# Will this change to a Trainium2 kernel pass its check?

The kernel runs 4 model parts in a row (lintf, samvit, mingru, tinystar) on the 8 cores of one Trainium2 chip. It is written with Tile and Bass and kept as a source tree under src/, which a build step joins into one file. The check builds it, runs it in the instruction-level simulator with the race detector on, and compares the outputs with a reference. The source before the change passes.

## The change

~~~diff
--- a/src/common/exchange.py
+++ b/src/common/exchange.py
@@ -30,15 +30,17 @@
     return _broadcast(p, name, every, mine, ready, repeat="R p f -> S p R f")
 def scatter(p, name, out, mine, ready, pattern="R p S f -> S p R f", **sizes):
     return _broadcast(p, name, out, mine, ready, rearrange=pattern, sizes=sizes or None)
-def swap(p, name, theirs, mine, ready):
-    arrived, sent = _semaphores(p, name)
+def swap(p, *sends):
+    ends = [_semaphores(p, name) for name, *_ in sends]
     pool = p.nc.gpsimd
     for arm in pool.switch_core_id(n=CORES_PER_NODE):
         peer = get_cc_xor_peer_info(arm.logical, 4)
-        pool.wait_ge(ready.sem, ready.count)
-        pool.remote_dma(theirs, mine, remote_sem=arrived, local_sem=sent, pid=peer.peer_pid, routing_id=peer.peer_routing_id, dma_engine_mask=peer.peer_dma_mask)
+        for (arrived, sent), (_, theirs, mine, ready) in zip(ends, sends):
+            for m in flat(ready):
+                pool.wait_ge(m.sem, m.count)
+            pool.remote_dma(theirs, mine, remote_sem=arrived, local_sem=sent, pid=peer.peer_pid, routing_id=peer.peer_routing_id, dma_engine_mask=peer.peer_dma_mask)
     n = bin(peer.peer_dma_mask).count("1")
-    return _track(p, arrived, n, theirs, sent, n, mine)
+    return [_track(p, arrived, n, theirs, sent, n, mine) for (arrived, sent), (_, theirs, mine, _) in zip(ends, sends)]
 def to_first(p, name, pieces, ready):
     arrived, sent = _semaphores(p, name)
     pool = p.nc.gpsimd
@@ -49,12 +51,12 @@
         for m in flat(ready):
             pool.wait_ge(m.sem, m.count)
         for gathered, mine in pieces:
-            pool.remote_dma(gathered[rank], mine, remote_sem=arrived, local_sem=sent, pid=first.pnc, routing_id=first.rid, dma_engine_mask=mask)
+            pool.remote_dma(gathered[rank], mine(rank), remote_sem=arrived, local_sem=sent, pid=first.pnc, routing_id=first.rid, dma_engine_mask=mask)
         own = len(pieces) * bin(mask).count("1")
         if rank:
             pool.nop().then_inc(arrived, len(pieces) * TO_FIRST)
         if own < len(pieces) * 16:
             pool.nop().then_inc(sent, len(pieces) * 16 - own)
     for gathered, mine in pieces:
-        p.foreign += [(arrived, len(pieces) * TO_FIRST, gathered), (sent, len(pieces) * 16, mine)]
+        p.foreign += [(arrived, len(pieces) * TO_FIRST, gathered), (sent, len(pieces) * 16, mine(0))]
 
--- a/src/common/slots.py
+++ b/src/common/slots.py
@@ -2,7 +2,8 @@
 from src.common.isa import BF16
 PLAN = pack("recv", 0, ("l_attend", "t_sum"), [
     ("l.states", (128, 8, 260), BF16),
-    ("l.pair", (128, 2, 512), BF16),
+    ("l.h2far", (128, 512), BF16),
+    ("l.qfar", (128, 2, 512), BF16),
     ("s.other", (128, 384), BF16),
     ("s.halves", (128, 768), BF16),
     ("m.pieces", (128, 8, 160), BF16),
--- a/src/lintf/loads.py
+++ b/src/lintf/loads.py
@@ -18,6 +18,6 @@
     ups = [Batch(f"l.up{k}", [(t("l.up")[:, k, :], up[:, k, :])]) for k in range(4)]
     vec = wide_loads([i(n) for n in C.WIDE_M], t("l.wide_m")) + tall_loads([i("b_mup")], t("l.tall"))
     out += [Batch("l.vec", vec), Batch("l.rows2", rows[3:]), *ups]
-    out += [Batch(f"l.down{c}", pieces(t("l.down"), down, 8 * c, 8 * c + 8, 4)) for c in range(2)]
+    out += [Batch(f"l.down{c}", pieces(t("l.down"), down, 4 * c, 4 * c + 4, 1)) for c in range(2)]
     return out
 
--- a/src/lintf/mix.py
+++ b/src/lintf/mix.py
@@ -17,7 +17,7 @@
 def residual(p):
     t = p.t
     parts = [(t("l.wide_m"), FOUR), (t("l.tall"), [slice(0, 128)])]
-    columns(p, t("l.cols")[:, 8:32], parts, 0, p.stream.mark("l.vec"), p.act)
+    columns(p, t("l.cols")[:, 8:24], parts, 0, p.stream.mark("l.vec"), p.act)
     bias = bias_row(p, t("l.rows"), C.ROW_O, ALL, 128)
     return chain(p, p.bank[RESIDUAL].ap, [(t("ident"), t("l.x")), bias], [p.bank[RESIDUAL].free, p.stream.mark("l.rows2")], part="first")
 def summed(p, states):
--- a/src/lintf/mlp.py
+++ b/src/lintf/mlp.py
@@ -1,5 +1,7 @@
+from concourse import bass
+from src.common import exchange
 from src.common.gelu import up_gelu
-from src.common.isa import FN
+from src.common.isa import ALU, FN
 from src.common.mm import bias_row, chain
 from src.common.norm import centred, statistics
 from src.common.turn import bf16, scaled, turn
@@ -7,13 +9,14 @@
 from src.common.warm import spin
 from src.lintf import config as C
 from src.lintf.mix import ALL, RESIDUAL
+PARTS = (4, 5)
 def norm(p, x1, gap):
     t, cols, bank = p.t, p.t("l.cols"), p.bank[RESIDUAL]
     root = statistics(p, bank.ap, [ALL], t("stat"), t("mean"), t("root")[:, 0:1], C.EPS, x1)
     p.act.engine.preload_act_table(FN.Gelu_apprx_tanh)
     gap()
-    spin(p, 4, 2, after=p.steps[0])
-    spin(p, 4, 2, after=p.steps[1])
+    spin(p, 6, 2, after=p.steps[0])
+    spin(p, 6, 2, after=p.steps[1])
     xn = centred(p, t("l.xn"), bank.ap, t("mean"), t("root")[:, 0:1], root)
     bank.free = xn
     low, high = turn(p, t("l.xn"), (4, 5), (FOUR[0:2], FOUR[2:4]), xn)
@@ -25,15 +28,34 @@
                        C.column(cols, C.NORM_M, k, C.GAIN), C.column(cols, C.NORM_M, k, C.BIAS), turned)
         p.bank[b].free = m
         marks.append(m)
-    spin(p, 6, 3, after=high)
-    return marks
-def stage(p, x1, gap):
+    return marks, high
+def stage(p, x1, gap, side_pe, side):
     t, bank = p.t, p.bank[RESIDUAL]
-    spin(p, 4, 2)
-    h2 = norm(p, x1, gap)
-    hid = up_gelu(p, t("l.hid"), t("l.h2T"), t("l.up"), t("l.cols"), C.BIAS_UP, (0, 1, 2, 3), h2, [p.stream.mark("l.up0", "l.up1", "l.up2", "l.up3")] * 4, plain=True)
-    steps = [(t("l.hid")[:, j, :], t("l.down")[:, j, :], hid[j], p.stream.mark(f"l.down{j // 8}")) for j in range(16)]
-    m = chain(p, bank.ap, [bias_row(p, t("l.rows"), C.ROW_DOWN, ALL, 128)] + steps, bank.free, part="next")
-    bank.free = p.dve.after(m).tensor_copy(t("l.pair")[:, 1, :], bank.ap)
-    return bank.free
+    spin(p, 6, 2)
+    h2, high = norm(p, x1, gap)
+    (far,) = exchange.swap(p, ("h2", t("l.h2far"), t("l.h2T").rearrange("p k r -> p (k r)"), h2))
+    p.stream.through("s.wk", after=far.here)
+    m = chain(p, bank.ap, [bias_row(p, t("l.rows"), C.ROW_DOWN, ALL, 128)], bank.free, part="next")
+    bank.free = x1 = p.act.after(m).copy(t("l.x1z")[:, 0, :], bank.ap)
+    spin(p, 6, 2, after=high)
+    landed = [p.stream.mark("l.up0", "l.up1", "l.up2", "l.up3")] * 2
+    up = lambda slot, xT, ring, ready: up_gelu(p, t("l.hid")[:, slot, :, :], xT, t("l.up"), t("l.cols"), C.BIAS_UP, ring, ready, landed, plain=True)
+    own = up(0, t("l.h2T"), (0, 1), h2)
+    other = up(1, t("l.h2far").rearrange("p (k r) -> p k r", k=4), (2, 3), far.there)
+    shares = []
+    for c in range(2):
+        slot_pe, slot = (1 - side_pe, 1 - side) if c == 0 else (side_pe, side)
+        part = p.bank[PARTS[c]]
+        hid = lambda j: t("l.hid")[:, bass.ds(slot_pe, 1), j, :].rearrange("p a r -> p (a r)")
+        steps = [(hid(j), t("l.down")[:, j, :], own[j], other[j], p.stream.mark(f"l.down{j // 4}")) for j in range(8)]
+        m = chain(p, part.ap, steps, part.free)
+        residual = t("l.x1z")[:, bass.ds(slot, 1), :].rearrange("p a n -> p (a n)")
+        part.free = p.dve.after(m, x1, p.empty).tensor_tensor(t("l.q")[:, c, :], part.ap, residual, ALU.add)
+        shares.append(part.free)
+    rows, rest = exchange.swap(p, *[(name, t("l.qfar")[:, c, :], t("l.q")[:, c, :], shares[c]) for c, name in enumerate(("rows", "rest"))])
+    p.stream.through("s.up2", after=rows.here)
+    return [rows.there, shares[0]], [rest.there, shares[1]]
+def output(p, c, ready):
+    t = p.t
+    return p.dve.after(ready).tensor_tensor(t("l.y")[:, c : c + 1, :], t("l.q")[:, c : c + 1, :], t("l.qfar")[:, c : c + 1, :], ALU.add)
 
--- a/src/lintf/plan.py
+++ b/src/lintf/plan.py
@@ -1,22 +1,27 @@
 from src.common.arena import pack
 from src.common.isa import BF16, F32
-A, M = "l_attend", "l_mlp"
+A, M, SAMVIT = "l_attend", "l_mlp", "s_mlp"
 PLAN = [
     *pack("const", 1024, (A, M), [
         ("l.wide_a", (2, 512), BF16),
-        ("l.tall", (16, 128), BF16),
-        ("l.cols", (128, 32), F32),
+        ("l.wide_m", (2, 512), BF16),
+        ("l.tall", (8, 128), BF16),
+        ("l.cols", (128, 24), F32),
         ("l.rows", (5, 512), BF16),
     ]),
-    *pack("recv", 16640, (A, M), [("l.wide_m", (2, 512), BF16)]),
     *pack("w1", 0, (A, M), [
         ("l.wk", (128, 4, 512), BF16),
         ("l.wv", (128, 4, 512), BF16),
         ("l.wq", (128, 4, 512), BF16),
         ("l.wo", (128, 4, 512), BF16),
-        ("l.up", (128, 4, 2048), BF16),
-        ("l.down", (128, 16, 512), BF16),
+        ("l.up", (128, 4, 1024), BF16),
+        ("l.down", (128, 8, 512), BF16),
     ]),
+    *pack("w1", 32768, (M, SAMVIT), [
+        ("l.q", (128, 2, 512), BF16),
+        ("l.y", (128, 2, 512), BF16),
+    ]),
+    *pack("w1", 36864, (A, M), [("l.x1z", (128, 2, 512), F32)]),
     *pack("act", 0, (A, M), [
         ("l.x", (128, 512), BF16),
         ("l.xn", (128, 512), BF16),
@@ -32,7 +37,7 @@
         ("l.mix", (128, 8, 64), BF16),
         ("l.mT", (128, 4, 128), BF16),
         ("l.h2T", (128, 4, 128), BF16),
-        ("l.hid", (128, 16, 128), BF16),
+        ("l.hid", (128, 2, 8, 128), BF16),
     ]),
 ]
 
--- a/src/main.py
+++ b/src/main.py
@@ -1,7 +1,7 @@
 from src import schedule
 ALL = ("core_a", "core_b", "hbm")
 def input_shard_spec():
-    spec = {"lintf_x": (ALL, None)}
+    spec = {"lintf_x": (ALL, None), "lintf_w_mup": (None, "core_a"), "lintf_b_mup": ("core_a",), "lintf_w_mdown": ("core_a", None)}
     for n in ("w_q", "w_k", "w_v", "w_up"):
         spec["samvit_" + n] = (None, "core_a")
     for n in ("b_q", "b_k", "b_v", "b_up"):
--- a/src/mingru/plan.py
+++ b/src/mingru/plan.py
@@ -16,7 +16,7 @@
         ("m.wf", (128, 4, 128), BF16),
         ("m.wo", (128, 8, 512), BF16),
     ]),
-    *pack("w1", 0, ("s_attend", M), [
+    *pack("w1", 0, ("m_scan", M), [
         ("m.gate", (128, 4, 1536), BF16),
         ("m.up", (128, 4, 1536), BF16),
         ("m.down", (128, 12, 512), BF16),
--- a/src/samvit/attend.py
+++ b/src/samvit/attend.py
@@ -1,4 +1,3 @@
-from concourse import bass
 from src.common.isa import ALU, FN
 from src.common.mm import bias_row, chain, cols_by, rows_by
 from src.common.norm import centred, roots, statistics
@@ -9,7 +8,8 @@
 EVEN, ODD = 5, 6
 Q_BANKS, K_BANKS = (2, 3, 7), (0, 1, 2)
 def empty(p):
-    m = p.pool.memset(p.t("s.hank")[32:64, :, :], 0.0)
+    m = p.pool.memset(p.t("l.x1z")[:, 1, :], 0.0)
+    m = p.pool.after(m).memset(p.t("s.hank")[32:64, :, :], 0.0)
     p.empty = p.pool.after(m).memset(p.t("s.hank")[64:128, :, :], 0.0)
 def ahead(p):
     parts = [(p.t("s.wide"), JOINED), (p.t("s.wide"), SIX), (p.t("s.tall"), [slice(0, 128)]), (p.t("s.bias"), hidden(12))]
@@ -22,12 +22,11 @@
     t, bank = p.t, p.bank[(EVEN, ODD)[par]]
     steps = [(t("flip")[:, c : c + 128], t("s.hank")[:, par::2, c : c + 128]) for c in range(0, 128, 32)]
     chain(p, bank.ap[:, 0:384], steps, [bank.free, p.empty, p.stream.mark("s.hank")], part="first")
-def norm(p, side, rows):
+def norm(p, rows):
     t, cols = p.t, p.t("s.cols")
-    x = t("l.pair")[:, bass.ds(side, 1), :]
+    x = t("l.y")[:, 0:1, :]
     root = statistics(p, x, [(slice(None), c) for c in C.CHUNKS], t("stat"), t("mean"), t("root")[:, 0:1], C.EPS, rows)
     xn = centred(p, t("s.xn")[:, 0:512].rearrange("p (a f) -> p a f", a=1), x, t("mean"), t("root")[:, 0:1], root)
-    p.dve.tensor_copy(t("s.x"), x)
     spin(p, 4, 2, after=rows)
     spin(p, 4, 2, after=p.steps[0])
     turned = turn(p, t("s.xn")[:, 0:512], (1, 0), (REPEATED[4:6], REPEATED[0:4]), xn)[::-1]
@@ -55,6 +54,6 @@
     v = p.dve.after(v).tensor_copy(t("s.v"), vb.ap[:, 0:384].rearrange("p (h f) -> p h f", h=6))
     vb.free = v
     return [q, k], v
-def stage(p, side, rows):
-    return project(p, norm(p, side, rows))
+def stage(p, rows):
+    return project(p, norm(p, rows))
 
--- a/src/samvit/mlp.py
+++ b/src/samvit/mlp.py
@@ -10,7 +10,7 @@
 def halves(p, pair):
     return [p.pairs[pair][:, 0, :], p.pairs[pair][:, 1, 0:256]]
 def early(p, mT):
-    t, x = p.t, p.t("s.x").rearrange("p a f -> p (a f)")
+    t, x = p.t, p.t("l.y")[:, 0, :]
     for c, out in enumerate(halves(p, RESIDUAL)):
         cols = C.COLS[c]
         steps = [(t("ident"), x[:, C.CHUNKS[c]]), bias_row(p, t("s.rows"), C.ROW_O, cols, 128)]
--- a/src/samvit/plan.py
+++ b/src/samvit/plan.py
@@ -21,7 +21,6 @@
     ]),
     *pack("w4", 18432, (FIRST, A), [("s.hank", (128, 6, 224), BF16)]),
     *pack("act", 0, (A, M), [
-        ("s.x", (128, 1, 512), BF16),
         ("s.xn", (128, 768), BF16),
         ("s.mT", (128, 3, 128), BF16),
     ]),
--- a/src/schedule.py
+++ b/src/schedule.py
@@ -39,7 +39,7 @@
         p = Program(tc, ins, outs, PLAN, stack)
         t, nc = p.t, p.nc
         p.stream.add(l_loads.batches(p))
-        side = nc.vector.snap(nc.vector.partition_id() // 4)
+        side, side_pe = (e.snap(e.partition_id() // 4) for e in (nc.vector, nc.tensor))
         p.gathered = slots.gathered(p)
         with p.section("stack"):
             p.stream.through("l.rows2")
@@ -52,22 +52,21 @@
             states = exchange.gather(p, "states", t("l.states"), t("l.mine").rearrange("p j f -> p (j f)"), mine)
             s_attend.empty(p)
             p.stream.unpark("s.vec", "s.rows")
-            p.stream.through("s.wq", after=states.here)
-            y = l_mlp.stage(p, l_mix.stage(p, k, states), gap=lambda: s_attend.ahead(p))
+            p.stream.through("l.down1", after=states.here)
+            rows, rest = l_mlp.stage(p, l_mix.stage(p, k, states), lambda: s_attend.ahead(p), side_pe, side)
             s_attend.prepare(p)
             s_attend.position_bias(p, 0)
             s_attend.position_bias(p, 1)
             warm.spin(p, 0, 1)
-            rows = exchange.swap(p, "rows", t("l.pair")[:, 0, :], t("l.pair")[:, 1, :], y)
-            p.stream.through("s.up2", after=rows.here)
-            qk, v = s_attend.stage(p, side, [y, rows.there])
+            qk, v = s_attend.stage(p, l_mlp.output(p, 0, rows))
+            y0 = l_mlp.output(p, 1, rest)
             folds = m_windows.prepare(p)
             mT = s_scores.stage(p, qk, v)
-            heads = exchange.swap(p, "heads", t("s.other"), t("s.mT").rearrange("p j r -> p (j r)"), mT)
+            (heads,) = exchange.swap(p, ("heads", t("s.other"), t("s.mT").rearrange("p j r -> p (j r)"), mT))
             p.stream.through("m.wo1", after=heads.here)
             s_mlp.early(p, mT)
             part = s_mlp.stage(p, heads)
-            exchange.to_first(p, "y0", [(slots.by_rank(p.gathered["y0"]), t("l.pair")[:, 1, :])], None)
+            exchange.to_first(p, "y0", [(slots.by_rank(p.gathered["y0"]), lambda rank: t("l.y")[:, 1 - rank // 4, :])], y0)
             halves = exchange.scatter(p, "halves", t("s.halves"), t("s.part"), part, "R (m S j) c -> S (R m j) c", m=4, j=4)
             p.stream.through("m.gate1", after=halves.here)
             ready = m_windows.ahead(p)
@@ -93,7 +92,8 @@
             t_query.prepare(p, pieces.here)
             q, k, v = t_query.stage(p, y2)
             y2 = m_mlp.output(p)
-            exchange.to_first(p, "y1y2", [(slots.by_fours(p.gathered["y1"]), t("m.y1")), (slots.by_fours(p.gathered["y2"]), t("m.y2"))], [y1, y2])
+            outs = [(slots.by_fours(p.gathered[name]), lambda rank, name=name: t("m." + name)) for name in ("y1", "y2")]
+            exchange.to_first(p, "y1y2", outs, [y1, y2])
             mT = t_attend.stage(p, q, k, v)
             h2 = t_mlp.project(p, mT)
             h2s = exchange.gather(p, "h2s", t("t.h2s"), t("t.h2T").rearrange("p k r -> p (k r)"), h2)
--- a/src/tinystar/plan.py
+++ b/src/tinystar/plan.py
@@ -20,7 +20,7 @@
         ("t.vn", (128, 12, 6, 64), BF16),
     ]),
     *pack("w4", 18432, ("s_mlp", A), [("t.kT", (128, 12, 3, 128), BF16)]),
-    *pack("w1", 36864, ("s_attend", A), [
+    *pack("w1", 36864, ("m_scan", A), [
         ("t.wq", (128, 6, 768), BF16),
         ("t.wk", (128, 6, 2, 64), BF16),
         ("t.wv", (128, 6, 64), BF16),
~~~

## Review

The diff moves the rows swap of src/schedule.py into l_mlp.stage, which also gains the swaps h2 and rest, puts loads through l.down1 after the states gather, and moves wk and up2 behind the new swaps. Which sections, stream calls and exchanges stand around those hunks in src/schedule.py, and in what order?

~~~text
$ cat -n src/schedule.py | sed -n '28,107p'
28	PLAN = [*consts.PLAN, *slots.PLAN, *l_plan.PLAN, *s_plan.PLAN, *m_plan.PLAN, *t_plan.PLAN]
29	def fill(p, core):
30	    s_small, first, second = s_loads.batches(p, core)
31	    m_small, own, gate, up, down = m_loads.batches(p)
32	    t_small, keys, values, t_first, t_late = t_loads.batches(p, core)
33	    for small in (s_small, m_small, t_small):
34	        p.stream.park(small)
35	    for batches in (first, second, own[:3], keys, own[3:], gate, up, down, t_first, values, t_late):
36	        p.stream.add(batches)
37	def run(tc, ins, outs):
38	    with ExitStack() as stack, tc.manual_schedule():
39	        p = Program(tc, ins, outs, PLAN, stack)
40	        t, nc = p.t, p.nc
41	        p.stream.add(l_loads.batches(p))
42	        side = nc.vector.snap(nc.vector.partition_id() // 4)
43	        p.gathered = slots.gathered(p)
44	        with p.section("stack"):
45	            p.stream.through("l.rows2")
46	            core = nc.sync.partition_id()
47	            fill(p, core)
48	            norm.roots(p)
49	            consts.make(p)
50	            nc.gpsimd.remote_dma_hostgen_rebase()
51	            k, mine = l_attend.stage(p)
52	            states = exchange.gather(p, "states", t("l.states"), t("l.mine").rearrange("p j f -> p (j f)"), mine)
53	            s_attend.empty(p)
54	            p.stream.unpark("s.vec", "s.rows")
55	            p.stream.through("s.wq", after=states.here)
56	            y = l_mlp.stage(p, l_mix.stage(p, k, states), gap=lambda: s_attend.ahead(p))
57	            s_attend.prepare(p)
58	            s_attend.position_bias(p, 0)
59	            s_attend.position_bias(p, 1)
60	            warm.spin(p, 0, 1)
61	            rows = exchange.swap(p, "rows", t("l.pair")[:, 0, :], t("l.pair")[:, 1, :], y)
62	            p.stream.through("s.up2", after=rows.here)
63	            qk, v = s_attend.stage(p, side, [y, rows.there])
64	            folds = m_windows.prepare(p)
65	            mT = s_scores.stage(p, qk, v)
66	            heads = exchange.swap(p, "heads", t("s.other"), t("s.mT").rearrange("p j r -> p (j r)"), mT)
67	            p.stream.through("m.wo1", after=heads.here)
68	            s_mlp.early(p, mT)
69	            part = s_mlp.stage(p, heads)
70	            exchange.to_first(p, "y0", [(slots.by_rank(p.gathered["y0"]), t("l.pair")[:, 1, :])], None)
71	            halves = exchange.scatter(p, "halves", t("s.halves"), t("s.part"), part, "R (m S j) c -> S (R m j) c", m=4, j=4)
72	            p.stream.through("m.gate1", after=halves.here)
73	            ready = m_windows.ahead(p)
74	            doubled = t_keys.double(p)
75	            t_keys.turn(p, range(0, 5), (6, 7, 4, 5), doubled)
76	            piece = m_windows.stage(p, folds, ready, halves.there)
77	            p.act.engine.preload_act_table(FN.Silu)
78	            pieces = exchange.gather(p, "pieces", t("m.pieces"), t("m.piece").rearrange("p k r -> p (k r)"), piece)
79	            p.stream.through("m.up1", after=pieces.here)
80	            y1 = m_windows.rows(p)
81	            t_query.ahead(p)
82	            p.dve.after(p.stream.mark("t.vec")).tensor_scalar(t("t.eighth"), t("t.rows")[0:2, :], 0.125, None, ALU.mult)
83	            t_keys.turn(p, range(5, 8), (4, 5, 6, 7), doubled)
84	            warm.spin(p, 1, 4)
85	            g = m_scan.stage(p, pieces, ready)
86	            norm.roots(p)
87	            trail = exchange.scatter(p, "trail", t("m.gT"), t("m.g"), g)
88	            p.stream.through("t.vn", after=trail.here)
89	            m_mlp.early(p, y1)
90	            t_keys.turn(p, range(8, 12), (3, 4, 5, 6), doubled)
91	            warm.spin(p, 1, 3)
92	            y2 = m_mlp.stage(p, trail)
93	            t_query.prepare(p, pieces.here)
94	            q, k, v = t_query.stage(p, y2)
95	            y2 = m_mlp.output(p)
96	            exchange.to_first(p, "y1y2", [(slots.by_fours(p.gathered["y1"]), t("m.y1")), (slots.by_fours(p.gathered["y2"]), t("m.y2"))], [y1, y2])
97	            mT = t_attend.stage(p, q, k, v)
98	            h2 = t_mlp.project(p, mT)
99	            h2s = exchange.gather(p, "h2s", t("t.h2s"), t("t.h2T").rearrange("p k r -> p (k r)"), h2)
100	            for name in ("y1", "y2"):
101	                p.foreign.append((h2s.here.sem, h2s.here.count, p.gathered[name]))
102	            t_mlp.rows(p)
103	            warm.spin(p, 6, 6)
104	            part = t_mlp.stage(p, h2s)
105	            shares = exchange.scatter(p, "shares", t("t.shares"), t("t.part"), part, "R p (S c) -> S p R c")
106	            exchange.gather(p, "all", t("t.all"), t("t.y"), t_total.stage(p, shares))
107	        with tc.If(core == 0):
~~~

src/schedule.py:52-63 shows the sends and stream calls in order; the section around them opens at line 44. The diff's swap rests on _semaphores and _track. Which semaphores does src/common/exchange.py take per name, and how are their counts, waits and foreign entries formed?

~~~text
$ cat -n src/common/exchange.py | sed -n '1,62p'
1	from concourse.libnrt import CoreAddress, get_dma_mask_from_physical, logical_to_physical_core_id
2	from concourse.replica_groups import get_cc_xor_peer_info
3	from src.common.isa import GROUP
4	from src.common.lanes import Mark
5	CORES_PER_NODE = 128
6	TO_FIRST = 4 * 16 + 4 * 8
7	class Sent:
8	    def __init__(self, here, there):
9	        self.here, self.there = here, there
10	def _semaphores(p, name):
11	    return [p.tc.alloc_semaphore(f"{name}_{end}", fresh=True) for end in ("in", "out")]
12	def _track(p, arrived, n, dst, sent, m, src):
13	    p.foreign += [(arrived, n, dst), (sent, m, src)]
14	    return Sent(Mark(sent, m), Mark(arrived, n))
15	def flat(marks):
16	    if isinstance(marks, (list, tuple)):
17	        return [m for part in marks for m in flat(part)]
18	    return [] if marks is None else [marks]
19	def _broadcast(p, name, dst, src, ready, **how):
20	    arrived, sent = _semaphores(p, name)
21	    pool, last = p.nc.gpsimd, flat(ready)
22	    p.pool.after(last[:-1])
23	    if not p.entered:
24	        how["bir_kernel_barrier"], p.entered = GROUP, True
25	    trigger = pool.remote_dma_broadcast_einops(dst, src, remote_sem=arrived, local_sem=sent, **how)
26	    if last:
27	        trigger.wait_op(last[-1].sem, last[-1].count, "sem-ge")
28	    return _track(p, arrived, trigger.ins.remote_sem_inc(), dst, sent, pool.remote_dma_broadcast_local_sem_inc, src)
29	def gather(p, name, every, mine, ready):
30	    return _broadcast(p, name, every, mine, ready, repeat="R p f -> S p R f")
31	def scatter(p, name, out, mine, ready, pattern="R p S f -> S p R f", **sizes):
32	    return _broadcast(p, name, out, mine, ready, rearrange=pattern, sizes=sizes or None)
33	def swap(p, name, theirs, mine, ready):
34	    arrived, sent = _semaphores(p, name)
35	    pool = p.nc.gpsimd
36	    for arm in pool.switch_core_id(n=CORES_PER_NODE):
37	        peer = get_cc_xor_peer_info(arm.logical, 4)
38	        pool.wait_ge(ready.sem, ready.count)
39	        pool.remote_dma(theirs, mine, remote_sem=arrived, local_sem=sent, pid=peer.peer_pid, routing_id=peer.peer_routing_id, dma_engine_mask=peer.peer_dma_mask)
40	    n = bin(peer.peer_dma_mask).count("1")
41	    return _track(p, arrived, n, theirs, sent, n, mine)
42	def to_first(p, name, pieces, ready):
43	    arrived, sent = _semaphores(p, name)
44	    pool = p.nc.gpsimd
45	    for arm in pool.switch_core_id(n=CORES_PER_NODE):
46	        rank = arm.logical % 8
47	        here, there = (logical_to_physical_core_id(k) for k in (arm.logical, arm.logical - rank))
48	        first, mask = CoreAddress.from_physical(there), get_dma_mask_from_physical(here, there)
49	        for m in flat(ready):
50	            pool.wait_ge(m.sem, m.count)
51	        for gathered, mine in pieces:
52	            pool.remote_dma(gathered[rank], mine, remote_sem=arrived, local_sem=sent, pid=first.pnc, routing_id=first.rid, dma_engine_mask=mask)
53	        own = len(pieces) * bin(mask).count("1")
54	        if rank:
55	            pool.nop().then_inc(arrived, len(pieces) * TO_FIRST)
56	        if own < len(pieces) * 16:
57	            pool.nop().then_inc(sent, len(pieces) * 16 - own)
58	    for gathered, mine in pieces:
59	        p.foreign += [(arrived, len(pieces) * TO_FIRST, gathered), (sent, len(pieces) * 16, mine)]
~~~

src/common/exchange.py:10-14 showed one fresh in and out semaphore per name and a foreign entry for each end of a swap; lines 58-59 do so for to_first. The file imports Mark from src/common/lanes.py. How does that file place waits, keep marks and count steps on each engine?

~~~text
$ cat -n src/common/lanes.py | sed -n '1,75p'
1	EPOCH = [0]
2	class Mark:
3	    def __init__(self, sem, count):
4	        self.sem, self.count, self.epoch = sem, count, EPOCH[0]
5	class Quiet:
6	    def __init__(self, lane):
7	        self.lane = lane
8	    def __getattr__(self, op):
9	        return lambda *args, **how: self.lane.issue(op, False, args, how)
10	class Lane:
11	    def __init__(self, name, engine, sem):
12	        self.name, self.engine, self.sem = name, engine, sem
13	        self.quiet = Quiet(self)
14	        self.begin()
15	    def begin(self):
16	        self.count, self.covered, self.seen, self.touched = 0, True, {}, {}
17	    def after(self, *marks):
18	        for m in marks:
19	            if isinstance(m, (list, tuple)):
20	                self.after(*m)
21	            elif m is not None and m.epoch == EPOCH[0] and self.seen.get(id(m.sem), 0) < m.count:
22	                self.engine.wait_ge(m.sem, m.count)
23	                self.seen[id(m.sem)] = m.count
24	        return self
25	    def issue(self, op, marked, args, how):
26	        for a in (*args, *how.values()):
27	            tensor = getattr(a, "tensor", None)
28	            if tensor is not None and tensor.name not in self.touched:
29	                self.touched[tensor.name] = a
30	        inst = getattr(self.engine, op)(*args, **how)
31	        self.covered = marked
32	        if not marked:
33	            return None
34	        inst.then_inc(self.sem, 1)
35	        self.count += 1
36	        return Mark(self.sem, self.count)
37	    def __getattr__(self, op):
38	        return lambda *args, **how: self.issue(op, True, args, how)
~~~

src/common/lanes.py:17-36 showed that after emits a wait only for marks of the current epoch above the count seen, and issue records the first access per tensor in touched. Which lines of src/ use foreign, touched, epoch or section, and where are park, through and Program defined?

~~~text
$ grep -rnE 'foreign|touched|EPOCH|class |\.section\(|def (through|park|unpark|mark|add|pack|section)|l\.pair|"l_mlp"|m_scan|"s_mlp"|"s_attend"' src
src/tinystar/plan.py:5:    *pack("const", 4608, ("s_attend", S), [
src/tinystar/plan.py:22:    *pack("w4", 18432, ("s_mlp", A), [("t.kT", (128, 12, 3, 128), BF16)]),
src/tinystar/plan.py:23:    *pack("w1", 36864, ("s_attend", A), [
src/tinystar/plan.py:28:    *pack("w2", 20480, ("m_scan", S), [
src/samvit/plan.py:3:FIRST, A, M = "l_attend", "s_attend", "s_mlp"
src/samvit/attend.py:27:    x = t("l.pair")[:, bass.ds(side, 1), :]
src/schedule.py:14:from src.mingru import scan as m_scan
src/schedule.py:44:        with p.section("stack"):
src/schedule.py:61:            rows = exchange.swap(p, "rows", t("l.pair")[:, 0, :], t("l.pair")[:, 1, :], y)
src/schedule.py:70:            exchange.to_first(p, "y0", [(slots.by_rank(p.gathered["y0"]), t("l.pair")[:, 1, :])], None)
src/schedule.py:85:            g = m_scan.stage(p, pieces, ready)
src/schedule.py:101:                p.foreign.append((h2s.here.sem, h2s.here.count, p.gathered[name]))
src/common/slots.py:5:    ("l.pair", (128, 2, 512), BF16),
src/common/arena.py:3:STAGES = ("l_attend", "l_mlp", "s_attend", "s_mlp", "m_scan", "m_gates", "m_mlp", "t_attend", "t_mlp", "t_sum")
src/common/arena.py:18:def pack(region, start, span, items):
src/common/arena.py:34:class Arena:
src/common/stream.py:6:class Batch:
src/common/stream.py:9:class Stream:
src/common/stream.py:17:    def add(self, batches):
src/common/stream.py:19:    def through(self, name, after=None):
src/common/stream.py:26:    def park(self, batches):
src/common/stream.py:28:    def unpark(self, *names):
src/common/stream.py:56:    def mark(self, *names):
src/common/lanes.py:1:EPOCH = [0]
src/common/lanes.py:2:class Mark:
src/common/lanes.py:4:        self.sem, self.count, self.epoch = sem, count, EPOCH[0]
src/common/lanes.py:5:class Quiet:
src/common/lanes.py:10:class Lane:
src/common/lanes.py:16:        self.count, self.covered, self.seen, self.touched = 0, True, {}, {}
src/common/lanes.py:21:            elif m is not None and m.epoch == EPOCH[0] and self.seen.get(id(m.sem), 0) < m.count:
src/common/lanes.py:28:            if tensor is not None and tensor.name not in self.touched:
src/common/lanes.py:29:                self.touched[tensor.name] = a
src/common/exchange.py:7:class Sent:
src/common/exchange.py:13:    p.foreign += [(arrived, n, dst), (sent, m, src)]
src/common/exchange.py:59:        p.foreign += [(arrived, len(pieces) * TO_FIRST, gathered), (sent, len(pieces) * 16, mine)]
src/common/program.py:3:from src.common.lanes import EPOCH, Lane
src/common/program.py:5:class Bank:
src/common/program.py:8:class Program:
src/common/program.py:25:    def section(self, name):
src/common/program.py:27:        EPOCH[0] += 1
(50 lines in all)
~~~

src/common/arena.py:3 puts s_mlp before m_scan in STAGES; the listing showed Program at src/common/program.py:8 and Stream at src/common/stream.py:9. By what rule does src/common/arena.py give bytes to l.q, l.y, l.x1z, l.qfar and reject overlaps, and is a tile's span more than a check?

~~~text
$ cat -n src/common/arena.py | sed -n '1,75p'
1	from concourse import mybir
2	from src.common.isa import BF16, F32
3	STAGES = ("l_attend", "l_mlp", "s_attend", "s_mlp", "m_scan", "m_gates", "m_mlp", "t_attend", "t_mlp", "t_sum")
4	SIZES = {
5	    "const": 19968,
6	    "w1": 49152,
7	    "w2": 61440,
8	    "w3": 11264,
9	    "w4": 27648,
10	    "recv": 17664,
11	    "act": 22528,
12	}
13	START = {}
14	for _name, _size in SIZES.items():
15	    START[_name] = sum(SIZES[k] for k in START)
16	TOTAL = sum(SIZES.values())
17	WIDTH = {BF16: 2, F32: 4}
18	def pack(region, start, span, items):
19	    out, at = [], start
20	    for name, shape, dtype in items:
21	        free = WIDTH[dtype]
22	        for n in shape[1:]:
23	            free *= n
24	        out.append((name, START[region] + at, free, shape, dtype, (STAGES.index(span[0]), STAGES.index(span[1]))))
25	        at += (free + 31) // 32 * 32
26	    assert at <= SIZES[region], f"{region}: {at} bytes packed, {SIZES[region]} in the region"
27	    return out
28	def check(plan):
29	    assert len({p[0] for p in plan}) == len(plan), "two tensors of one name"
30	    for i, (a, at, n, _, _, span) in enumerate(plan):
31	        for b, bt, m, _, _, other in plan[:i]:
32	            if at < bt + m and bt < at + n and span[0] <= other[1] and other[0] <= span[1]:
33	                raise AssertionError(f"{a} and {b} share bytes in one stage")
34	class Arena:
35	    def __init__(self, tc, plan, stack):
36	        check(plan)
37	        nc = self.nc = tc.nc
38	        base = (nc.sbuf_base + 63) // 64 * 64
39	        pad = base - nc.sbuf_base
40	        stack.enter_context(nc.sbuf_tensor("arena", [128, TOTAL + pad], mybir.dt.uint8))
41	        self.plan = {p[0]: p for p in plan}
42	        self.base, self.placed = base, {}
43	        self.pairs = [stack.enter_context(nc.psum_tensor(f"pair{i}", [128, 2, 512], F32)) for i in range(4)]
44	    def ap(self, name):
45	        if name not in self.placed:
46	            _, at, _, shape, dtype, _ = self.plan[name]
47	            self.placed[name] = self.nc.alloc_sbuf_tensor_at(name, list(shape), dtype, offset=self.base + at)
48	        t = self.placed[name]
49	        return t[tuple(slice(None) for _ in shape_of(t))]
50	def shape_of(t):
51	    return t.shape
~~~

The earlier listing placed section, park, through, unpark and mark in src/common/stream.py and program.py. Which queue issues each batch, what does after gate, and do later loads inherit that gate?

~~~text
$ cat -n src/common/stream.py | sed -n '1,75p'
1	from src.common.isa import F32
2	from src.common.lanes import Mark
3	RING = 32
4	IN_FLIGHT = 4_000_000
5	LARGE = 60_000
6	class Batch:
7	    def __init__(self, name, loads, queue="sync"):
8	        self.name, self.loads, self.queue = name, loads, queue
9	class Stream:
10	    def __init__(self, program):
11	        self.nc = program.nc
12	        self.ring = [program.tc.alloc_semaphore(f"load{i}") for i in range(RING)]
13	        self.order, self.issued, self.parked = [], 0, {}
14	        self.begin()
15	    def begin(self):
16	        self.count, self.live, self.done, self.flying = [0] * RING, {}, [], []
17	    def add(self, batches):
18	        self.order += batches
19	    def through(self, name, after=None):
20	        self.hold(after)
21	        while True:
22	            batch = self.order.pop(0)
23	            self.issue(batch)
24	            if batch.name == name:
25	                return
26	    def park(self, batches):
27	        self.parked |= {b.name: b for b in batches}
28	    def unpark(self, *names):
29	        for name in names:
30	            self.issue(self.parked.pop(name))
31	    def hold(self, mark):
32	        if mark is not None:
33	            self.nc.sync.wait_ge(mark.sem, mark.count)
34	    def issue(self, batch):
35	        large = size_of(batch.loads[0][0]) >= LARGE
36	        groups = [[load] for load in batch.loads] if large else [batch.loads]
37	        self.live[batch.name] = [self.load(group, getattr(self.nc, batch.queue)) for group in groups]
38	    def load(self, loads, engine):
39	        slot = self.issued % RING
40	        self.issued += 1
41	        if self.count[slot]:
42	            engine.wait_ge(self.ring[slot], self.count[slot])
43	        self.count[slot] += 16 * len(loads)
44	        mark = Mark(self.ring[slot], self.count[slot])
45	        if engine is self.nc.sync:
46	            self.make_room(sum(size_of(dst) for dst, _ in loads), mark)
47	        for dst, src in loads:
48	            engine.dma_start(out=dst, in_=src).then_inc(self.ring[slot], 16)
49	        self.done += [(mark, dst) for dst, _ in loads]
50	        return mark
51	    def make_room(self, size, mark):
52	        while self.flying and sum(n for n, _ in self.flying) + size > IN_FLIGHT:
53	            _, oldest = self.flying.pop(0)
54	            self.nc.sync.wait_ge(oldest.sem, oldest.count)
55	        self.flying.append((size, mark))
56	    def mark(self, *names):
57	        return [self.live.get(n) for n in names]
58	    def finish(self, done):
59	        for mark, ap in self.done:
60	            t = ap.tensor
61	            done.setdefault((mark.sem, mark.count), []).append(t[tuple(slice(None) for _ in t.shape)])
62	def size_of(ap):
63	    n = 4 if ap.dtype == F32 else 2
64	    for k in ap.shape:
65	        n *= k
66	    return n
~~~

The listing of foreign and EPOCH pointed to src/common/program.py:3-27. How are the foreign entries consumed at the end of a section, and does any line there wait in the middle of the section for the out semaphore of y0?

~~~text
$ cat -n src/common/program.py | sed -n '1,75p'
1	from contextlib import contextmanager
2	from src.common.arena import Arena
3	from src.common.lanes import EPOCH, Lane
4	from src.common.stream import Stream
5	class Bank:
6	    def __init__(self, ap):
7	        self.ap, self.free = ap, None
8	class Program:
9	    def __init__(self, tc, ins, outs, plan, stack):
10	        self.tc, self.nc = tc, tc.nc
11	        nc = tc.nc
12	        self.ins = {k: v[tuple(slice(None) for _ in v.shape)] for k, v in ins.items()}
13	        self.outs = [v[:, :] for v in outs]
14	        engines = dict(pe=nc.tensor, act=nc.scalar, dve=nc.vector, pool=nc.gpsimd)
15	        self.lanes = {k: Lane(k, e, tc.alloc_semaphore("lane_" + k)) for k, e in engines.items()}
16	        self.pe, self.act, self.dve, self.pool = (self.lanes[k] for k in engines)
17	        self.arena = Arena(tc, plan, stack)
18	        self.pairs = self.arena.pairs
19	        self.bank = [Bank(self.pairs[i // 2][:, i % 2, :]) for i in range(8)]
20	        self.stream = Stream(self)
21	        self.entered = False
22	    def t(self, name):
23	        return self.arena.ap(name)
24	    @contextmanager
25	    def section(self, name):
26	        done = {}
27	        EPOCH[0] += 1
28	        with self.tc.tile_critical(name=name, done=done):
29	            for lane in self.lanes.values():
30	                lane.begin()
31	            for bank in self.bank:
32	                bank.free = None
33	            self.stream.begin()
34	            self.foreign = []
35	            yield
36	            self.stream.finish(done)
37	            for sem, count, ap in self.foreign:
38	                done.setdefault((sem, count), []).append(whole(ap))
39	            for lane in self.lanes.values():
40	                assert lane.covered, f"{name}: the last instructions of {lane.name} raise nothing"
41	                if lane.count:
42	                    done.setdefault((lane.sem, lane.count), []).extend(whole(a) for a in lane.touched.values())
43	def whole(ap):
44	    t = ap.tensor
45	    return t[tuple(slice(None) for _ in t.shape)]
~~~

src/common/stream.py:31-33 gates through after, program.py:36-38 uses foreign for done and emits no wait, and arena.py:28-33 checks stage spans. Thus l.y may meet m.down before y0_out is waited on. Which lines of lib/concourse model order between remote DMAs of a queue and races?

~~~text
$ grep -rnE '[Rr]ace.?[Dd]etect|vector.?clock|happens.?before|in.?order.*(dma|queue|ring)|fifo' lib/concourse
(library or docs, not printed)
~~~

The lib/concourse listing gave names in race_detector.pyi but no queue-order rule. From src/schedule.py:70 and the diff, the y0 send reads l.y; exchange.py gives it y0_out. Which docs lines say whether a later completion on the same DMA queue or ring orders an earlier transfer for the detector?

~~~text
$ grep -rnE '[Rr]ace (detector|detection)|same (DMA )?(queue|ring|engine)|remote_dma|queue order|FIFO' docs
(library or docs, not printed)
~~~

The earlier listing pointed to lib/concourse/race_detector.pyi:75-241: which of its lines say how two DMAs of one queue, their rings and their completions are ordered?

~~~text
$ grep -rnE 'queue|ring|order|dma|DMA|sender|earlier|semaphore' lib/concourse/race_detector.pyi
(library or docs, not printed)
~~~

The race_detector.pyi result, lines 125-142, concerns a DMA handed to prove_dma_ring_prefix whose semaphore increment has not landed and whose own packets are already registered and proved complete by its listed descriptors: its completion also proves the reads whose packets lie no further along a listed ring than the position given for that ring. This may close y0 against m.down if an awaited later send lists rings that hold the y0 packets. Which lib/concourse lines name the queue or ring of remote_dma and of its broadcast form?

~~~text
$ grep -rnE 'remote_dma.*(\bring|queue|earlier|order)|(\brings?\b|queue|in order|earlier).*(remote_dma|hostgen|remote DMA)|hostgen.*(\brings?\b|queue)' lib/concourse
(library or docs, not printed)
~~~

The lib listing speaks of the hostgen queue in the singular; which engines the sends share stays unseen. The diff also alters spin's second argument and up_gelu's banks. In src/common, how do these two, and chain, use banks and waits?

~~~text
$ grep -rnE 'def (spin|up_gelu|chain|pieces|gelu)|\bring\b|landed|bank\[|\.free\b|part [!=]=|start=|enumerate|zip\(|p\.steps' src/common
src/common/mm.py:1:def chain(p, out, steps, ready=None, part=None):
src/common/mm.py:2:    for i, (a, b, *marks) in enumerate(steps):
src/common/mm.py:5:        m = (lane if last else lane.quiet).matmul(out, a, b, start=part != "next" and i == 0, stop=last, skip_group_check=part is not None)
src/common/turn.py:7:    for b, ks in zip(banks, tiles):
src/common/turn.py:8:        dst = bf16(p.bank[b])
src/common/turn.py:9:        for n, s in enumerate(ks):
src/common/turn.py:11:            lane = p.pe.after(ready, p.bank[b].free)
src/common/norm.py:11:    for i, c in enumerate(chunks):
src/common/norm.py:16:    p.steps = (m, mark)
src/common/warm.py:1:def spin(p, bank, count, after=None):
src/common/warm.py:4:    out = p.bank[bank].ap.rearrange("p (a n) -> p a n", a=4)
src/common/warm.py:6:        lane = p.pe.after(after, p.bank[bank].free)
src/common/warm.py:7:        m = (lane if i == count - 1 else lane.quiet).matmul(out, ident, wide, start=True, stop=True)
src/common/arena.py:30:    for i, (a, at, n, _, _, span) in enumerate(plan):
src/common/stream.py:12:        self.ring = [program.tc.alloc_semaphore(f"load{i}") for i in range(RING)]
src/common/stream.py:42:            engine.wait_ge(self.ring[slot], self.count[slot])
src/common/stream.py:44:        mark = Mark(self.ring[slot], self.count[slot])
src/common/stream.py:48:            engine.dma_start(out=dst, in_=src).then_inc(self.ring[slot], 16)
src/common/consts.py:18:    for i, value in enumerate(EPS):
src/common/vectors.py:2:def every(step, k, start=0):
src/common/vectors.py:14:def pieces(tile, src, first, last, step):
src/common/vectors.py:17:    return [(stack[i : i + 1, : v.shape[0]], v.rearrange("(a n) -> a n", a=1)) for i, v in enumerate(vectors)]
src/common/vectors.py:27:    dst = p.bank[bank].ap.bitcast(BF16)
src/common/vectors.py:29:    for i, (stack, s) in enumerate(todo):
src/common/vectors.py:32:        lane_ = p.pe.after(ready, p.ident_ready, p.bank[bank].free)
src/common/vectors.py:37:    p.bank[bank].free = out
src/common/gelu.py:4:def up_gelu(p, hid, xT, w, cols, bias, ring, ready, landed, per_bank=PER_BANK, plain=False):
src/common/gelu.py:10:        bank = p.bank[ring[(g // per_bank) % len(ring)]]
src/common/gelu.py:14:                lane = p.pe.after(ready, landed[g // per_bank], bank.free)
src/common/gelu.py:16:                m = (lane if last else lane.quiet).matmul(bank.ap[:, (j - g) * rows : (j - g + 1) * rows], w[:, k, units[j]], xT[:, k, :], start=k == 0, stop=k == deep - 1)
src/common/gelu.py:19:        bank.free = marks[-1]
src/common/thin.py:10:    for i, (k, x, *marks) in enumerate(steps):
src/common/thin.py:13:            lane = p.pe.after(ready, marks, None if onto else bank.free)
src/common/thin.py:16:                start=i == 0 and j == 0 and not onto, stop=last, skip_group_check=True)
src/common/thin.py:19:    for i, (k, a, b) in enumerate(steps):
src/common/thin.py:21:        m = (lane if i == len(steps) - 1 else lane.quiet).matmul(out[:, k, :], a, b, start=i == 0, stop=True, skip_group_check=True)
src/common/thin.py:25:    return chain(p, bank.ap[:, 0 : parts[0].shape[-1]], [(ones, x) for x in parts], [ready, bank.free])
src/common/thin.py:37:    m = bank.free = root_of(p, root, bank.ap[:, 0:rows], 1.0 / (128 * tiles), eps, m)
src/common/thin.py:45:    bank.free = c
src/common/thin.py:51:    m = bank.free = root_of(p, root, bank.ap[:, 0:rows], 1.0 / n, eps, m)
(44 lines in all)
~~~

The grep showed that spin takes a bank and waits on its free mark, and that up_gelu indexes landed by g // per_bank over its ring, which fits two banks per half if PER_BANK is 4. The engines of the hostgen queue stayed unseen. What does the check report, above all for l.y against m.down?

## Verdict

1. The MLP weights are split between core pairs. Each core computes half the hidden units for its own and its peer's rows, then swaps partial sums. Part c=0 selects slot 1-side and c=1 selects slot side, so l.y[:,0] holds the rows of side 1 on both cores. The old dynamic read of l.pair chose the same rows, and 1 - rank // 4 selects each core's own rows.
2. Receives: exchange.py:10-14 gives each swap fresh semaphores. The other half waits for far.there; output waits for rows.there or rest.there.
3. Memory: l.q starts at w1 32768, l.y at 34816 and l.x1z at 36864. The spans pass arena.py:28-33 against mingru and tinystar as moved; samvit's const placement was not read.
4. Loads: through("l.down1") precedes l_mlp.stage, so its marks exist (stream.py:56). s_attend.ahead was not opened; its marks are likely unparked at schedule.py:54.
5. PSUM: up_gelu, turn and spin wait on bank.free; the parts pass part.free to chain.
6. Main risk: l.pair was not reused, but m.down now overwrites l.y and no stage waits on y0_out. m.down is likely loaded after trail.here (schedule.py:70-88). The rule of prove_dma_ring_prefix, under the conditions given above, may cover the y0 read. The awaited halves, pieces and trail sends follow y0 on Pool, likely on rings covering y0. Shared rings were not shown, so this remains open but likely harmless.

Forecast: passes.

## The check

~~~text
tile_stack_lintf_samvit_mingru_tinystar.py: 46 modules, 1675 lines
Relative error of output 0 in the simulator: 3.418e-03
Relative error of output 1 in the simulator: 4.486e-03
Relative error of output 2 in the simulator: 5.460e-03
Relative error of output 3 in the simulator: 6.440e-03
1 passed
~~~

## What the pass rests on

The check passed with no race between the y0 send and m.down. The place of y0 ahead of the awaited halves, pieces and trail sends is likely what protects l.y. Which batches of src/mingru carry m.down, and by which name, so that its place relative to trail.here in the stream is settled?

~~~text
$ grep -rnE 'm\.down|m\.up|m\.gate|def batches|return|p\.pool' src/mingru
src/mingru/windows.py:9:    p.pool.after(p.empty).tensor_tensor(t("m.fold"), ident[:, 0:64], ident[:, 64:128], ALU.add)
src/mingru/windows.py:10:    p.pool.tensor_copy(t("m.order")[:, 0 : C.CRIT], ident[:N, C.REST : C.ROWS])
src/mingru/windows.py:11:    return p.pool.tensor_copy(t("m.order")[:, C.CRIT : C.ROWS], ident[:N, 0 : C.REST])
src/mingru/windows.py:15:    return p.pool.after(m).tensor_scalar(cols[:, C.SHIFTED : C.SHIFTED + 1], cols[:, C.BIAS_F : C.BIAS_F + 1], C.SHIFT, 0.5, ALU.add, ALU.mult)
src/mingru/windows.py:25:    return rms_norm(p, t("m.piece"), t("m.xq"), t("m.sq"), gain, (t("m.xg"), t("m.root")), C.EPS, p.bank[1], [sq, ready])
src/mingru/windows.py:32:    return [low.free, high.free]
src/mingru/mlp.py:12:    return onto_tiles(p, out, steps, [y1, bank.free])
src/mingru/mlp.py:26:        for b, w in ((gb, t("m.gate")), (ub, t("m.up"))):
src/mingru/mlp.py:28:                m = chain(p, p.bank[b].ap[:, n * rows : n * rows + rows], [(w[:, k, tile(4 * c + n)], t("m.h2T")[:, k, :]) for k in range(4)], [h2, p.stream.mark("m.gate0", "m.gate1", "m.up0", "m.up1"), p.bank[b].free])
src/mingru/mlp.py:33:    steps = [(j, t("m.hid")[:, j, :], hid[j // 4], p.stream.mark(f"m.down{j // 4}")) for j in range(12)]
src/mingru/mlp.py:34:    m = turned_product(p, bank, t("m.down"), steps, rows, 4, onto=True)
src/mingru/mlp.py:37:    return first
src/mingru/mlp.py:42:    return bank.free
src/mingru/plan.py:20:        ("m.gate", (128, 4, 1536), BF16),
src/mingru/plan.py:21:        ("m.up", (128, 4, 1536), BF16),
src/mingru/plan.py:22:        ("m.down", (128, 12, 512), BF16),
src/mingru/loads.py:3:def batches(p):
src/mingru/loads.py:9:    return [Batch("m.vec", vec, "scalar")], own, plain("gate", "w_mgate", 2), plain("up", "w_mup", 2), plain("down", "w_mdown", 4)
src/mingru/scan.py:13:    b = p.pool.after(a).tensor_scalar(feed, th, -0.5, 0.5, ALU.mult, ALU.add)
src/mingru/scan.py:22:    return m
~~~

The same order needs the batches after m.down. Which batches of src/tinystar hold t.vn, so that the load order in the stream up to t.vn is complete?

~~~text
$ grep -rnE 'Batch|def batches|return' src/tinystar/loads.py
3:from src.common.stream import Batch
15:    return loads
21:    return out
22:def batches(p, core):
24:    plain = lambda name, src: Batch("t." + name, [(t("t." + name), i(src).rearrange("(k p) n -> p k n", p=128))])
28:        Batch("t.vec", tall_loads([i(n) for n in C.TALL], t("t.tall")) + wide_loads([i("b_up")], t("t.bias")) + [
37:        Batch("t.pick", [(t("t.pick"), table[bass.ds(core, 1), :, :].rearrange("a i n -> (a i) n"))]),
38:        Batch("t.kn", cache(p, core, "k", t("t.kn"))),
40:    values = [Batch("t.vn", cache(p, core, "v", t("t.vn")))]
41:    new_key = Batch("t.wk", [(t("t.wk")[:, :, 0, :], i("w_k").rearrange("(k p) n -> p k n", p=128))])
43:    return small, keys, values, first, [plain("wo", "w_o"), plain("up", "w_up"), Batch("t.down", [(t("t.down"), tiled(i("w_down")))])]
~~~

The listings place m.down in the down batches of src/mingru/loads.py:9 and t.vn in values, and fill puts down before values, so m.down follows the hold on trail.here. Does the check object once the y0 send stands behind the trail send instead of ahead of it?

The y0 send reads one half of l.y, which lies at w1 bytes 34816 to 36864, and m.down, packed at w1 24576 to 36864, overwrites it after trail.here. No stage waits on y0_out; the protection likely comes from y0 standing ahead of the awaited halves, pieces and trail sends, whose completions may prove the y0 read if their rings cover it. With y0 issued after trail, trail.here proves nothing about it, and the race detector should report RaceCondition between the m.down load and the read of l.y.

~~~diff
--- a/src/schedule.py
+++ b/src/schedule.py
@@ -66,7 +66,6 @@
             p.stream.through("m.wo1", after=heads.here)
             s_mlp.early(p, mT)
             part = s_mlp.stage(p, heads)
-            exchange.to_first(p, "y0", [(slots.by_rank(p.gathered["y0"]), lambda rank: t("l.y")[:, 1 - rank // 4, :])], y0)
             halves = exchange.scatter(p, "halves", t("s.halves"), t("s.part"), part, "R (m S j) c -> S (R m j) c", m=4, j=4)
             p.stream.through("m.gate1", after=halves.here)
             ready = m_windows.ahead(p)
@@ -84,6 +83,7 @@
             g = m_scan.stage(p, pieces, ready)
             norm.roots(p)
             trail = exchange.scatter(p, "trail", t("m.gT"), t("m.g"), g)
+            exchange.to_first(p, "y0", [(slots.by_rank(p.gathered["y0"]), lambda rank: t("l.y")[:, 1 - rank // 4, :])], y0)
             p.stream.through("t.vn", after=trail.here)
             m_mlp.early(p, y1)
             t_keys.turn(p, range(8, 12), (3, 4, 5, 6), doubled)
~~~

Data race: the detector should report RaceCondition between the sync load of m.down, chunks 8 to 11, and the remote DMA that reads l.y for y0. The build should succeed and no semaphore deadlock should appear.

~~~text
tile_stack_lintf_samvit_mingru_tinystar.py: 46 modules, 1675 lines
E   concourse.bass_interp.WorkerRaceCondition: Worker process crashed during simulation: 1 (exit code 1), 2 (exit code 1), 3 (exit code 1), 4 (exit code 1), 5 (exit code 1), 6 (exit code 1), 7 (exit code 1), 8 (exit code 1)
E   Worker 1 raised bass_rust.RaceCondition: Single-core race (core 0)
E   WRITE(timed_kernel/m.down_151) without proper synchronization with prior op READ(timed_kernel/l.y_1832) that updates y0_out to 16, but this WRITE only waited on y0_out >= 0. The prior op reads the source of core 0's remote-DMA group 8: 1 of 1 directions arrived; core 0 semaphore 153: arrival value 16, this WRITE is ordered after 0 (semaphore values counted in increments since the start of the program). Both are SDMA packets (numbered per (queue, engine) ring, over the whole run, in the order their producers registered them): prior is packets on hostgen queue block 1 (after this core's REBASE #1) engines 0,1,2,3,4,5,6,7,8,9,10,11,12,13,14,15 (#4 on engine 0); current is packets on HWDGE queue of SP (qSPDynamicHW) engines 0,1,2,3,4,5,6,7,8,9,10,11,12,13,14,15 (#75 on engine 0): different DMA queues, and nothing but a waited semaphore orders packets across queues. Remedy: wait the earlier DMA's semaphore before issuing the later one.
E   Prior Instruction I-2945 :  PL RemoteDMAHostgenTriggerAnt wait:S[lane_dve]>=36 out=[dt.bfloat16@gathered_y0_set:[[1, 1], [1, 65536]]] in=[dt.bfloat16@timed_kernel/l.y_1832_set+512:[[1024, 128], [1, 512]]] local_sem_update=SyncUpdate(sync_type='semaphore', id=154, ant_name='y0_out', update_mode='sem-add-imm', update_value=16, update_reg=None) dma_engine_masks=[65535] alu_ops=[0] n_srcs=[1] n_dsts=[1] dst_core_ids=[4] dst_routing_ids=[0] dst_write_sems=[153] dst_write_sem_names=['y0_in'] src_core_ids=[256] src_read_sems=[256] src_read_sem_names=['']  layer=timed_kernel
E   Current Instruction I-3493 :  SP DMACopy wait:S[load27]>=32 out=[dt.bfloat16@timed_kernel/m.down_151_set+4096:[[6144, 128], [512, 4], [1, 512]]] in=[dt.bfloat16@mingru_w_mdown_set+524288:[[512, 128], [65536, 4], [1, 512]]] queue=qSPDynamicHW mode=Copy oob_is_err=True cce_op=AluOpType.bypass single_packet=False ant_dge_precooked=True  update:S[load4]+=16 layer=timed_kernel
E   Prior READ AP: PhysicalAccessPattern(ap=[[1024, 128], [1, 512]], offset=512, dtype=dt.bfloat16, dynamic_ap_info=None, memref='timed_kernel/l.y_1832', memsetref='timed_kernel/l.y_1832_set', shape_register=None, bass_ap=None)
E   Current WRITE AP: PhysicalAccessPattern(ap=[[6144, 128], [512, 4], [1, 512]], offset=4096, dtype=dt.bfloat16, dynamic_ap_info=None, memref='timed_kernel/m.down_151', memsetref='timed_kernel/m.down_151_set', shape_register=None, bass_ap=None)
E   Shadow view of prior READ:554
E   Shadow view of current WRITE:1013
E   Prior Instruction Traceback:
E     File "test_sim_stack_lintf_samvit_mingru_tinystar.py", line 1161, in test_tile_stack_lintf_samvit_mingru_tinystar
E       _rtest()
E     File "test_sim_stack_lintf_samvit_mingru_tinystar.py", line 867, in test_tile_stack_lintf_samvit_mingru_tinystar
E       _ret = tile_stack_lintf_samvit_mingru_tinystar_kernel(tc, ins, outs)
E     File "src/main.py:16, in tile_stack_lintf_samvit_mingru_tinystar_kernel
E       schedule__run(tc, ins, outs)
E     File "src/schedule.py:86, in schedule__run
E       common_exchange__to_first(p, "y0", [(common_slots__by_rank(p.gathered["y0"]), lambda rank: t("l.y")[:, 1 - rank // 4, :])], y0)
E     File "src/common/exchange.py:54, in common_exchange__to_first
E       pool.remote_dma(gathered[rank], mine(rank), remote_sem=arrived, local_sem=sent, pid=first.pnc, routing_id=first.rid, dma_engine_mask=mask)
E   Current Instruction Traceback:
E     File "test_sim_stack_lintf_samvit_mingru_tinystar.py", line 1161, in test_tile_stack_lintf_samvit_mingru_tinystar
E       _rtest()
E     File "test_sim_stack_lintf_samvit_mingru_tinystar.py", line 867, in test_tile_stack_lintf_samvit_mingru_tinystar
E       _ret = tile_stack_lintf_samvit_mingru_tinystar_kernel(tc, ins, outs)
E     File "src/main.py:16, in tile_stack_lintf_samvit_mingru_tinystar_kernel
E       schedule__run(tc, ins, outs)
E     File "src/schedule.py:87, in schedule__run
E       p.stream.through("t.vn", after=trail.here)
E     File "src/common/stream.py:23, in through
E       self.issue(batch)
E     File "src/common/stream.py:37, in issue
E       self.live[batch.name] = [self.load(group, getattr(self.nc, batch.queue)) for group in groups]
E     File "src/common/stream.py:48, in load
E       engine.dma_start(out=dst, in_=src).then_inc(self.ring[slot], 16)
E   caused by RuntimeError: in instruction I-3493: OpDebugInfo(OpDebugInfoData { op_name: None, tensorizer_id: None, filename: Some("tile_stack_lintf_samvit_mingru_tinystar.py"), lineno: Some(151), bass_funcname: Some("common_stream__Stream.load"), kernel_name: Some("test_tile_stack_lintf_samvit_mingru_tinystar:timed_kernel"), 
E   (The other workers' errors are in this exception's `raised`, and on stderr.)
1 failed
~~~

## Why

In src/schedule.py the y0 send reads one half of l.y, which lies in region w1 at bytes 34816 to 36864, and m.down later covers those bytes. The sync queue loads m.down after its wait on trail.here, and no printed line makes that queue wait on y0_out. In the version that passed, y0 stands ahead of the halves, pieces and trail sends, whose out semaphores that queue awaits. With only y0 moved behind trail, the detector raised RaceCondition on core 0: the m.down write was ordered after y0_out >= 0, not 16. The runs do not isolate which of the three sends protects l.y, or through which rings. To carry away: in these runs, with m.down loaded over l.y, y0 ahead of halves, pieces and trail passed, and y0 behind trail raced.

Read before the verdict: src/schedule.py:28-107, src/common/exchange.py:1-62, src/common/lanes.py:1-75, src/common/arena.py:1-75, src/common/stream.py:1-75, src/common/program.py:1-75.
